# Will this change to a Trainium2 kernel pass its check?

The kernel runs 3 model parts in a row (tinystar, lstm, stablelm) on the 8 cores of one Trainium2 chip. It is written with Tile and Bass and kept as a source tree under src/, which a build step joins into one file. The check builds it, runs it in the instruction-level simulator with the race detector on, and compares the outputs with a reference. The source before the change passes.

## The change

~~~diff
--- a/src/duet.py
+++ b/src/duet.py
@@ -35,9 +35,6 @@
         return lambda s: cell.drive(s, self.arena, self.ls, i, quarters, step)
     def second_drive(self, s):
         self.drive(0, range(4), (1,))(s)
-    def shift(self, s):
-        for n in (1, 2):
-            heads.shift(s, self.arena, self.c, self.sl, n, 3 + n)
     def fold(self, n):
         return lambda s: heads.fold(s, self.sl, n)
     def warm(self, n, bank=5):
@@ -64,6 +61,8 @@
         heads.rotate(s, self.sl)
     def queries(self, s):
         heads.spread(s, self.arena, self.c, self.sl, self.decode)
+    def new_scores(self, s):
+        heads.new_scores(s, self.arena, self.sl)
     def scores(self, g):
         return lambda s: self.decode.scores(s, g)
     def rows(self, *groups):
@@ -83,37 +82,44 @@
     def finished(self, half):
         return lambda s: self.decode.finish(s, half)
     def ahead(self):
-        return {0: {FORGET: (self.shift, self.fold(1))}, 2: {FORGET: (self.own_rows(1),), IN: (self.first_rows(1),)}}
+        return {0: {FORGET: (self.warm(6),)}, 2: {FORGET: (self.own_rows(1),), IN: (self.first_rows(1),)}}
     def turned(self, s):
         heads.turned(s, self.arena, self.c, self.sl)
     def pieces(self):
         low, high, y0, y1 = (0, 1), (2, 3), list(self.outputs.y0.values()), self.outputs.y1
         return (
-            (self.second_drive, self.pump(3), self.drive(1, low), self.warm(2), self.turn(6)),
-            (self.drive(1, high), self.own_inputs, self.pump(3), self.drive(2, low), self.own_rows(0), self.first_rows(0), self.warm(4, 7), self.decode.prepare,
-             self.turn(6)),
-            (self.pump(2), self.drive(2, high), self.drive(3, low + high), self.fold(2)),
-            (self.pump(3), self.turned, self.qkv(0), self.qkv(1), self.stored(*y0[:2])),
-            (self.own_columns, self.pump(3), self.rotate, self.qkv(2), self.queries, self.scores(0), self.rows(0)),
-            (self.pump(3), self.scores(1), self.own_rows(2), self.weigh(0), self.scores(2), self.rows(1), self.spread(0), self.weigh(1), self.stored(*y0[2:4])),
-            (self.pump(2), self.scores(3), self.rows(2), self.mixed(0), self.rows(3), self.weigh(2), self.spread(1), self.own_rows(3)),
-            (self.mixed(1), self.taken(0), self.finished(0), self.weigh(3), self.spread(2), self.mixed(2), self.spread(3), self.mixed(3), self.own_rows(4, 5),
-             self.stored(*y0[4:], y1[0])),
+            (self.second_drive, self.pump(3), self.drive(1, low), self.turn(6)),
+            (self.drive(1, high), self.own_inputs, self.pump(3), self.drive(2, low), self.own_rows(0), self.first_rows(0), self.warm(3, 7), self.decode.prepare,
+             self.turn(3)),
+            (self.pump(2), self.drive(2, high), self.drive(3, low + high), self.turn(3)),
+            (self.pump(3), self.turned, self.fold(2), self.qkv(0), self.qkv(1)),
+            (self.own_columns, self.pump(2), self.qkv(2), self.rotate, self.own_rows(2), self.queries, self.scores(0), self.pump(1), self.rows(0), self.new_scores, self.scores(1),
+             self.weigh(0)),
+            (self.pump(3), self.scores(2), self.rows(1), self.weigh(1), self.spread(0), self.rows(2), self.scores(3), self.weigh(2), self.mixed(0), self.rows(3),
+             self.spread(1), self.weigh(3)),
+            (self.pump(2), self.mixed(1), self.spread(2), self.taken(0), self.mixed(2), self.spread(3), self.finished(0), self.mixed(3), self.taken(1),
+             self.finished(1)),
+            (self.own_rows(3, 4, 5), self.stored(*y0, y1[0])),
         )
     def sends(self):
         ls, sl, out = self.ls, self.sl, self.outputs
         first = lambda n, *rows: [lambda: self.exchange.to_first(*(out.rows(ls, i) for i in rows), kept=[out.tokens(ls, n)])]
         store = lambda *ns: [lambda: out.store_tokens(*ns)]
-        behind = (first(0), first(1), [], first(2) + store(0, 1), first(3, 0), first(4) + store(2, 3), first(5),
-                  store(4, 5) + [lambda: out.store_rows(0)])
-        return [([lambda: self.exchange.gather(sl.x[:], ls.first[:])] if n == 2 else [], b) for n, b in enumerate(behind)]
+        mixes = [lambda h=h: self.exchange.gather(sl.mixall[h][:].rearrange("p r u b -> p r (u b)"), sl.mixt[h][:].rearrange("p u b -> p (u b)"))
+                 for h in range(2)]
+        ahead = {2: [lambda: self.exchange.gather(sl.x[:], ls.first[:])], 7: mixes[:1]}
+        behind = (first(0), first(1), [], first(2), first(3, 0), first(4), first(5), mixes[1:] + store(*range(6)) + [lambda: out.store_rows(0)])
+        return [(ahead.get(n, []), b) for n, b in enumerate(behind)]
     def run(self, outputs):
         self.outputs = outputs
         lanes, arena, c, ls, sl, ahead = self.lanes, self.arena, self.c, self.ls, self.sl, self.ahead()
         start.send_inputs(ls, self.exchange)
         with Section(lanes, "start_state") as s:
             start.start_state(s, arena, c, ls)
+            for n in (1, 2):
+                heads.shift(s, arena, c, sl, n, 1 + n)
             c.table(s, Act.Exp)
+            heads.fold(s, sl, 1)
         for n, (pieces, sends) in enumerate(zip(self.pieces(), self.sends())):
             steps.run(lanes, arena, c, ls, n, self.stream, self.exchange, pieces, sends, ahead.get(n, {}))
             if n == 2:
@@ -122,18 +128,14 @@
                 norm.power(lanes, c, sl, self.exchange.cc.last_trigger)
                 with Section(lanes, "centre") as s:
                     heads.centre(s, sl)
-        with Section(lanes, "mix") as s:
-            self.taken(1)(s)
-            self.finished(1)(s)
+        for half in range(2):
+            output.run(lanes, arena, sl, half)
+        with Section(lanes, "rows") as s:
             self.own_rows(6, 7)(s)
-        for half in range(2):
-            self.exchange.gather(sl.mixall[half][:].rearrange("p r u b -> p r (u b)"), sl.mixt[half][:].rearrange("p u b -> p (u b)"))
-        output.run(lanes, arena, sl, 0)
-        output.run(lanes, arena, sl, 1)
         rows = [outputs.rows(ls, i) for i in (1, 2, 3)]
         last = [(sl.y2all[half][part], sl.y2[half][part], lambda r, half=half, part=part: sl.y2all[half][part, r, :], range(8))
                 for half, part in enumerate((slice(0, 64), slice(64, 128)))]
-        self.exchange.to_first(*rows[:2], last[0], rows[2], last[1], settle=ls.y0[:])
+        self.exchange.to_first(*rows[:2], *last, rows[2], settle=ls.y0[:])
         for i in (1, 2, 3):
             outputs.store_rows(i)
         for half in range(2):
--- a/src/stablelm/attend.py
+++ b/src/stablelm/attend.py
@@ -2,7 +2,7 @@
 from src.common.types import P, Act, Alu, Axis
 from src.stablelm.config import CHUNK, E, HEADS, OWN, PARTS, PER, SCALE
 from src.stablelm.heads import regroup
-SCORES = MIX = (2, 3, 0, 1)
+SCORES, MIX = (2, 3, 2, 3), (0, 1, 2, 3)
 class Decode:
     def __init__(self, nc, arena, c, p):
         self.nc, self.arena, self.c, self.p = nc, arena, c, p
@@ -86,7 +86,7 @@
             s.done(lane, p.stat, p.weights, p.back, p.px[g])
     def mix(self, s, g):
         nc, p, bank = self.nc, self.p, MIX[g]
-        s.claim(s.pe, bank)
+        s.claim(s.pe, bank, ("gates", bank // 2))
         self.follow(s, s.pe, "spread", g)
         ps = self.arena.bank(bank)[:, 0:8 * PER]
         for b in range(g * PER, (g + 1) * PER):
@@ -120,12 +120,12 @@
         rows = slice(half * 64, half * 64 + 64)
         for g in (2 * half, 2 * half + 1):
             self.follow(s, s.pe, "taken", g)
-        s.claim(s.pe, 2 + half)
-        ps = self.arena.bank(2 + half)[rows, 0:OWN]
+        s.claim(s.pe, half)
+        ps = self.arena.bank(half)[rows, 0:OWN]
         for h in range(HEADS):
             last = nc.tensor.matmul(ps[:, h * E:(h + 1) * E], lhsT=p.m1[:, h, rows], rhs=p.stack[:], start=h == 0, stop=h == 3, skip_group_check=True)
         n = s.pe.mark(last)
-        s.done(s.pe, self.arena.pairs[1])
+        s.done(s.pe, self.arena.pairs[0])
         heads = lambda t: t.rearrange("p (h e) -> p h e", e=E)
         new = heads(p.qkv[rows, 2 * OWN:])
         s.claim(s.dve, "qkv")
@@ -134,7 +134,7 @@
         s.dve.wait_self()
         s.dve.wait(s.pe, n)
         n = s.dve.mark(nc.vector.tensor_tensor(p.mixb[rows, :], p.mix32[rows, :], ps, Alu.add))
-        s.done(s.dve, self.arena.pairs[1])
+        s.done(s.dve, self.arena.pairs[0])
         s.claim(s.pe, 7)
         s.pe.wait(s.dve, n)
         out = self.arena.bank16(7)[:, 0:P]
--- a/src/stablelm/heads.py
+++ b/src/stablelm/heads.py
@@ -108,8 +108,11 @@
         s.give(6, lane, moves.copy_after(s, lane, p.qx[rows, :, h, :], src, (s.pe, n)))
         decode.note(s, lane, "queries")
         s.done(lane, p.qx, arena.pairs[3])
+    s.done(s.pe, p.qd, c.ident, arena.pairs[3])
+def new_scores(s, arena, p):
     s.claim(s.pe, 7)
     s.dve.wait_self()
     s.give(7, s.dve, regroup(s, p, arena.bank(7), p.stat[:, 7, :], p.stat[:, 0, :], 0))
-    s.done(s.pe, p.qd, c.ident, arena.pairs[3])
+    s.done(s.pe, arena.pairs[3])
+    s.done(s.dve, arena.pairs[3])
 
--- a/src/stablelm/plan.py
+++ b/src/stablelm/plan.py
@@ -50,7 +50,7 @@
         self.px = [dead.take(f"sl_px{g}", [P, 2, 8, PER], BF16) for g in range(GROUPS)]
         self.conv = dead.take("sl_conv", [P, 2, P], F32)
         assert dead.at <= arena.region("const", skip=11 * KB).at
-        late = arena.region("act", skip=16 * KB)
+        late = arena.region("act", skip=34 * KB)
         self.mixb = late.take("sl_mixb", [P, OWN], BF16)
         self.mixt = [late.take(f"sl_mixt{i}", [P, 2, P // 2], BF16) for i in range(2)]
         self.y2 = [late.take(f"sl_y2{i}", [P, OWN], BF16) for i in range(2)]
~~~

## Review

This read of src/duet.py is to show how the pieces stand before the change and which of them use banks and tiles.

~~~text
$ cat -n src/duet.py | sed -n '1,80p'
1	from src.common import norm
2	from src.common.order import Section
3	from src.common.types import Act
4	from src.common.warm import warm
5	from src.lstm import cell, project, start, steps
6	from src.lstm.config import FORGET, IN
7	from src.stablelm import attend, heads, load, output
8	class Early:
9	    def __init__(self, lanes, arena, c, ls, sl, keys, ins, vectors):
10	        self.arena, self.c, self.ls, self.sl, self.keys, self.ins, self.lane = arena, c, ls, sl, keys, ins, vectors
11	    def vectors(self, s):
12	        load.small(s, self.ins, self.sl, self.lane)
13	    def columns(self, s):
14	        load.columns(s, self.arena, self.c, self.sl, 4)
15	    def hidden(self, s):
16	        self.keys.turn(s, 20)
17	    def wait(self, s):
18	        heads.shift(s, self.arena, self.c, self.sl, 0, 4)
19	        heads.fold(s, self.sl, 0)
20	    def hand_over(self, s, ready):
21	        start.turned(s, self.arena, self.c, self.ls, ready)
22	class Duet:
23	    def __init__(self, lanes, arena, c, ls, sl, keys, stream, exchange):
24	        self.lanes, self.arena, self.c, self.ls, self.sl, self.stream, self.exchange = lanes, arena, c, ls, sl, stream, exchange
25	        self.keys, self.decode, self.own = keys, attend.Decode(lanes.nc, arena, c, sl), lanes.dma()
26	    def turn(self, n):
27	        return lambda s: self.keys.turn(s, n)
28	    def pump(self, n, behind=False):
29	        def piece(s):
30	            if behind:
31	                s.sp.wait(s.dve, s.dve.n)
32	            self.stream.pump(s, n)
33	        return piece
34	    def drive(self, i, quarters, step=(0, 1)):
35	        return lambda s: cell.drive(s, self.arena, self.ls, i, quarters, step)
36	    def second_drive(self, s):
37	        self.drive(0, range(4), (1,))(s)
38	    def shift(self, s):
39	        for n in (1, 2):
40	            heads.shift(s, self.arena, self.c, self.sl, n, 3 + n)
41	    def fold(self, n):
42	        return lambda s: heads.fold(s, self.sl, n)
43	    def warm(self, n, bank=5):
44	        def piece(s):
45	            warm(s, self.arena, bank, self.c.ident[:], self.ls.w_back[:, 0, :], n)
46	            s.done(s.pe, self.c.ident)
47	        return piece
48	    def stored(self, *tensors):
49	        return lambda s: s.hold(s.dve, s.stated, *tensors)
50	    def own_inputs(self, s):
51	        project.own_columns(s, self.c, self.ls, s.dve)
52	    def own_rows(self, *steps):
53	        def piece(s):
54	            for n in steps:
55	                project.rows(s, self.arena, self.c, self.ls, n, 7, s.act)
56	        return piece
57	    def first_rows(self, n):
58	        return lambda s: project.first_rows(s, self.arena, self.ls, n, 6)
59	    def own_columns(self, s):
60	        load.own_input(s, self.c, self.sl, self.own)
61	    def qkv(self, part):
62	        return lambda s: heads.project(s, self.arena, self.c, self.sl, part)
63	    def rotate(self, s):
64	        heads.rotate(s, self.sl)
65	    def queries(self, s):
66	        heads.spread(s, self.arena, self.c, self.sl, self.decode)
67	    def scores(self, g):
68	        return lambda s: self.decode.scores(s, g)
69	    def rows(self, *groups):
70	        return lambda s: self.decode.rows(s, *groups)
71	    def weigh(self, g):
72	        return lambda s: self.decode.weigh(s, g)
73	    def spread(self, g):
74	        return lambda s: self.decode.spread(s, g)
75	    def mixed(self, g):
76	        return lambda s: self.decode.mix(s, g)
77	    def taken(self, half):
78	        def piece(s):
79	            self.decode.take(s, 2 * half)
80	            self.decode.take(s, 2 * half + 1)
~~~

Hazards in view from the change: banks shared by scores, mix and gates; the skip of 34 KB in the act region; fold order; the gather order. This read asks how Decode claims and releases banks.

~~~text
$ cat -n src/stablelm/attend.py | sed -n '1,80p'
1	from src.common import moves
2	from src.common.types import P, Act, Alu, Axis
3	from src.stablelm.config import CHUNK, E, HEADS, OWN, PARTS, PER, SCALE
4	from src.stablelm.heads import regroup
5	SCORES = MIX = (2, 3, 0, 1)
6	class Decode:
7	    def __init__(self, nc, arena, c, p):
8	        self.nc, self.arena, self.c, self.p = nc, arena, c, p
9	        self.counts = {}
10	    def note(self, s, lane, *key):
11	        self.counts.setdefault((s, *key), []).append((lane, lane.n))
12	    def follow(self, s, lane, *key):
13	        for other, n in self.counts.get((s, *key), ()):
14	            lane.wait(other, n)
15	    def prepare(self, s):
16	        for t in (self.p.qx, *self.p.px):
17	            out = t[:].rearrange("p a b c -> p (a b c)").rearrange("p (a n) -> p a n", n=2 * P)
18	            zero = self.c.ones[:].unsqueeze(1).to_broadcast([P, out.shape[1], 2 * P])
19	            s.act.mark(self.nc.scalar.activation(out, zero, Act.Copy, scale=0.0))
20	        s.done(s.act, self.p.qx, self.c.ones, *self.p.px)
21	    def scores(self, s, g):
22	        nc, p, bank = self.nc, self.p, SCORES[g]
23	        s.claim(s.pe, bank, ("gates", bank // 2))
24	        ps = self.arena.bank(bank)[:, 0:P].rearrange("p (h b) -> p h b", b=PER)
25	        for keys in p.keys[PARTS * g:PARTS * (g + 1)]:
26	            s.claim(s.pe, ("turned", keys.name))
27	        self.follow(s, s.pe, "queries")
28	        for b in range(g * PER, (g + 1) * PER):
29	            keys = p.keys[b // CHUNK]
30	            for t in range(2):
31	                last = nc.tensor.matmul(ps[:, :, b % PER], lhsT=keys[:, b % CHUNK, :, t], rhs=p.qx[:, t, :, b], start=b % PER + t == 0,
32	                                        stop=b % PER + t == PER, skip_group_check=True)
33	        s.pe.mark(last)
34	        self.note(s, s.pe, "scored", g)
35	        for keys in p.keys[PARTS * g:PARTS * (g + 1)]:
36	            s.give(keys.name, s.pe)
37	        s.done(s.pe, p.qx, self.arena.pairs[bank // 2], *p.keys[PARTS * g:PARTS * (g + 1)])
38	    def turned_scores(self, g):
39	        return self.arena.bank(SCORES[g])[:, P:2 * P]
40	    def rows(self, s, *groups):
41	        p, counts = self.p, []
42	        for g in groups:
43	            self.follow(s, s.act, "scored", g)
44	            counts.append(moves.copy(s, s.act, p.scores[:, g, :], self.arena.bank(SCORES[g])[:, 0:P]))
45	            s.done(s.act, p.scores, self.arena.pairs[SCORES[g] // 2])
46	        for g, n in zip(groups, counts):
47	            s.pe.wait(s.act, n)
48	            s.pe.mark(self.nc.tensor.transpose(self.turned_scores(g), p.scores[:, g, :], self.c.ident32[:]))
49	            self.note(s, s.pe, "rows", g)
50	            s.done(s.pe, p.scores, self.arena.pairs[SCORES[g] // 2], self.c.ident32)
51	    def weigh(self, s, g):
52	        nc, p, pair = self.nc, self.p, self.arena.pairs[SCORES[g] // 2]
53	        col = lambda i: p.stat[:, i, g:g + 1]
54	        self.follow(s, s.dve, "rows", g)
55	        s.dve.mark(nc.vector.reduce_max(col(1), self.turned_scores(g), axis=Axis.X))
56	        s.dve.wait_self()
57	        n = s.dve.mark(nc.vector.tensor_scalar(col(1), col(1), col(0), -SCALE, Alu.max, Alu.mult))
58	        s.act.wait(s.dve, n)
59	        s.act.mark(nc.scalar.activation(p.weights[:, g, :], self.turned_scores(g), Act.Exp, bias=col(1), scale=SCALE, accum_out=col(3)))
60	        s.act.mark(nc.scalar.activation(col(2), col(0), Act.Exp, bias=col(1), scale=SCALE))
61	        s.give(SCORES[g], s.act)
62	        self.note(s, s.act, "weighed", g)
63	        s.done(s.dve, p.stat, pair)
64	        s.done(s.act, p.stat, p.weights, pair)
65	    def spread(self, s, g):
66	        nc, p = self.nc, self.p
67	        col = lambda i: p.stat[:, i, g:g + 1]
68	        self.follow(s, s.dve, "weighed", g)
69	        s.dve.mark(nc.vector.tensor_tensor(col(4), col(3), col(2), Alu.add))
70	        s.dve.wait_self()
71	        s.dve.mark(nc.vector.reciprocal(col(4), col(4)))
72	        s.dve.wait_self()
73	        s.dve.mark(nc.vector.tensor_scalar(p.weights[:, g, :], p.weights[:, g, :], col(4), None, Alu.mult))
74	        s.dve.mark(nc.vector.tensor_tensor(col(5), col(2), col(4), Alu.mult))
75	        s.dve.wait_self()
76	        s.dve.mark(nc.vector.transpose(p.back[:, g, :], p.weights[:, g, :]))
77	        s.dve.wait_self()
78	        src = p.back[:, g, :].rearrange("p (r s b) -> p r s b", r=2, s=2)
79	        out = p.px[g][:].rearrange("p r (h s) b -> p h r s b", s=2)
80	        s.act.wait(s.dve, s.dve.n)
~~~

This read asks how mix, take and finish claim and release banks, and which engine reads each tile.

~~~text
$ cat -n src/stablelm/attend.py | sed -n '80,150p'
80	        s.act.wait(s.dve, s.dve.n)
81	        for h in range(HEADS):
82	            rows = slice(h * PER, (h + 1) * PER)
83	            moves.copy(s, s.dve if h < 2 else s.act, out[rows, h], src[rows])
84	        for lane in (s.act, s.dve):
85	            self.note(s, lane, "spread", g)
86	            s.done(lane, p.stat, p.weights, p.back, p.px[g])
87	    def mix(self, s, g):
88	        nc, p, bank = self.nc, self.p, MIX[g]
89	        s.claim(s.pe, bank)
90	        self.follow(s, s.pe, "spread", g)
91	        ps = self.arena.bank(bank)[:, 0:8 * PER]
92	        for b in range(g * PER, (g + 1) * PER):
93	            values, at = p.values[b // CHUNK], b % PER * 8
94	            s.arrived(s.pe, values)
95	            for pair in range(2):
96	                last = nc.tensor.matmul(ps[:, at:at + 8], lhsT=values[:, b % CHUNK, pair * P:(pair + 1) * P], rhs=p.px[g][:, pair, :, b % PER],
97	                                        start=at == 0 and pair == 0, stop=b % PER == PER - 1 and pair == 1, skip_group_check=True)
98	        s.pe.mark(last)
99	        self.note(s, s.pe, "mixed", g)
100	        s.done(s.pe, p.px[g], self.arena.pairs[bank // 2], *p.values[PARTS * g:PARTS * (g + 1)])
101	    def take(self, s, g):
102	        p, pair = self.p, self.arena.pairs[MIX[g] // 2]
103	        src = self.arena.bank(MIX[g])[:, 0:8 * PER].rearrange("p (b h s) -> p s h b", h=HEADS, s=2)
104	        for t, lane in enumerate((s.act, s.dve)):
105	            rows = slice(t * E, (t + 1) * E)
106	            self.follow(s, lane, "mixed", g)
107	            moves.copy(s, lane, p.m1[rows, :, g * PER:(g + 1) * PER], src[rows, t])
108	            self.note(s, lane, "taken", g)
109	            s.give(MIX[g], lane)
110	            s.done(lane, p.m1, pair)
111	    def new_weights(self, s, half):
112	        rows = slice(half * 64, half * 64 + 64)
113	        for g in (2 * half, 2 * half + 1):
114	            self.follow(s, s.dve, "spread", g)
115	        s.dve.wait_self()
116	        s.claim(s.pe, 6)
117	        s.give(6, s.dve, regroup(s, self.p, self.arena.bank(6), self.p.stat[:, 5, :], self.p.stat[:, 6, :], half, rows))
118	    def finish(self, s, half):
119	        nc, p = self.nc, self.p
120	        rows = slice(half * 64, half * 64 + 64)
121	        for g in (2 * half, 2 * half + 1):
122	            self.follow(s, s.pe, "taken", g)
123	        s.claim(s.pe, 2 + half)
124	        ps = self.arena.bank(2 + half)[rows, 0:OWN]
125	        for h in range(HEADS):
126	            last = nc.tensor.matmul(ps[:, h * E:(h + 1) * E], lhsT=p.m1[:, h, rows], rhs=p.stack[:], start=h == 0, stop=h == 3, skip_group_check=True)
127	        n = s.pe.mark(last)
128	        s.done(s.pe, self.arena.pairs[1])
129	        heads = lambda t: t.rearrange("p (h e) -> p h e", e=E)
130	        new = heads(p.qkv[rows, 2 * OWN:])
131	        s.claim(s.dve, "qkv")
132	        s.dve.wait_self()
133	        s.dve.mark(nc.vector.tensor_tensor(heads(p.mix32[rows, :]), new, p.stat[rows, 6, :].unsqueeze(2).to_broadcast([64, HEADS, E]), Alu.mult))
134	        s.dve.wait_self()
135	        s.dve.wait(s.pe, n)
136	        n = s.dve.mark(nc.vector.tensor_tensor(p.mixb[rows, :], p.mix32[rows, :], ps, Alu.add))
137	        s.done(s.dve, self.arena.pairs[1])
138	        s.claim(s.pe, 7)
139	        s.pe.wait(s.dve, n)
140	        out = self.arena.bank16(7)[:, 0:P]
141	        n = moves.turn(s, self.c, out, [p.mixb[rows, u * P:(u + 1) * P] for u in range(2)], rows)
142	        s.give(7, s.dve, moves.copy_after(s, s.dve, p.mixt[half][:].rearrange("p u b -> p (u b)"), out, (s.pe, n)))
143	        s.done(s.pe, p.m1, p.stack, p.mixb, self.c.ident, self.arena.pairs[3])
144	        s.alone(self.c, s.dve, p.mixt[half])
145	        s.done(s.dve, p.mix32, p.mixb, p.stat, p.qkv, self.arena.pairs[3])
~~~

This read asks how shift, fold, centre, turned, project and rotate in heads order their reads and writes.

~~~text
$ cat -n src/stablelm/heads.py | sed -n '1,80p'
1	from src.common import moves, norm
2	from src.common.types import Act, P, Alu, Axis
3	from src.stablelm.config import BATCH, E, EPS, GROUPS, HEADS, KT, OWN, PER, ROT
4	TURNED = (range(0, 5), range(5, 8))
5	def statistics(s, p):
6	    norm.finish_stats(s, p, EPS, p.x, norm.beside(p.x[:]))
7	def centre(s, p):
8	    out, x = p.xn[:].rearrange("p (r n) -> p r n", n=P), norm.features(p.x[:])
9	    ready = [norm.centre(s, out[:, 4 * h:4 * h + 4], x[:, 4 * h:4 * h + 4], p) for h in range(2)]
10	    s.done(s.dve, p.mv, p.rstd, p.xn, p.x)
11	    return max(ready)
12	def turned(s, arena, c, p):
13	    for h, lane in enumerate((s.dve, s.act)):
14	        tiles = TURNED[h]
15	        s.claim(s.pe, 6 + h)
16	        n = moves.turn(s, c, arena.bank16(6 + h), [p.xn[:, k * P:(k + 1) * P] for k in tiles])
17	        out = p.ht[:, tiles[0]:tiles[-1] + 1, :].rearrange("p k b -> p (k b)")
18	        moves.copy_after(s, lane, out, arena.bank16(6 + h)[:, 0:len(tiles) * P], (s.pe, n))
19	        s.give(6 + h, lane)
20	        s.give(("ht", h), lane)
21	        s.done(lane, p.ht, arena.pairs[3])
22	    s.done(s.pe, p.xn, c.ident, arena.pairs[3])
23	def shift(s, arena, c, p, n, bank):
24	    nc, w = s.lanes.nc, p.w[n]
25	    ps = arena.bank(bank)[:, 0:2]
26	    s.claim(s.pe, bank)
27	    s.arrived(s.pe, w)
28	    for h in range(2):
29	        for k in range(KT):
30	            last = nc.tensor.matmul(ps[:, h:h + 1], lhsT=w[:, k, h * P:(h + 1) * P], rhs=p.shift[:, k:k + 1], start=k + h == 0, stop=k + h == KT,
31	                                    skip_group_check=True)
32	    s.give(w.name, s.pe, s.pe.mark(last))
33	    s.dve.wait(s.pe, s.pe.n)
34	    col = p.shifted[:, 2 * n:2 * n + 2]
35	    s.give(bank, s.dve, moves.copy(s, s.dve, col, ps))
36	    s.dve.wait_self()
37	    for h in range(2):
38	        out = p.bias[:, n * OWN + h * P:n * OWN + (h + 1) * P]
39	        s.dve.mark(nc.vector.scalar_tensor_tensor(out, c.ident[:], col[:, h:h + 1], out, Alu.mult, Alu.add))
40	    s.done(s.pe, w, p.shift, arena.pairs[bank // 2])
41	    s.done(s.dve, p.bias, p.shifted, c.ident, arena.pairs[bank // 2])
42	def fold(s, p, n):
43	    nc, w = s.lanes.nc, p.w[n]
44	    s.claim(s.act, w.name)
45	    for k in range(KT // 2):
46	        s.dve.wait(s.act, s.act.mark(nc.scalar.activation(w[:, k, :], w[:, k, :], Act.Identity, scale=p.gain[:, k:k + 1])))
47	        high = p.gain[:, KT // 2 + k:KT // 2 + k + 1]
48	        s.dve.mark(nc.vector.scalar_tensor_tensor(w[:, k, :], w[:, KT // 2 + k, :], high, w[:, k, :], Alu.mult, Alu.add))
49	    for lane in (s.act, s.dve):
50	        s.done(lane, w, p.gain)
51	def project(s, arena, c, p, n):
52	    nc = s.lanes.nc
53	    bank, cols = 6 + n % 2, slice(n * OWN, (n + 1) * OWN)
54	    s.claim(s.pe, bank)
55	    ps = arena.bank(bank)[:, 0:OWN]
56	    for h in range(2):
57	        s.claim(s.pe, ("ht", h))
58	        for k in TURNED[h]:
59	            nc.tensor.matmul(ps, lhsT=p.ht[:, k, :], rhs=p.w[n][:, k, :], start=k == 0, stop=False)
60	    k = s.pe.mark(nc.tensor.matmul(ps, lhsT=c.ones[:, 0:P], rhs=p.bias[:, cols], start=False, stop=True))
61	    s.give(p.w[n].name, s.pe, k)
62	    lane = s.dve if n % 2 else s.act
63	    s.give(bank, lane, moves.copy_after(s, lane, p.qkv[:, cols], ps, (s.pe, k)))
64	    s.give("qkv", lane)
65	    s.hand(s.pe, p.ht)
66	    s.done(s.pe, p.w[n], p.bias, c.ones, arena.pairs[3])
67	    s.done(lane, p.qkv, arena.pairs[3])
68	def rotate(s, p):
69	    nc = s.lanes.nc
70	    x = p.qkv[:, 0:2 * OWN].rearrange("p (h t r) -> p h t r", h=2 * HEADS, r=ROT)[:, :, 0:2, :]
71	    a, b = (p.rot[:, i, :].rearrange("p (h t r) -> p h t r", t=2, r=ROT) for i in range(2))
72	    s.claim(s.dve, "qkv")
73	    s.dve.wait_self()
74	    s.dve.mark(nc.vector.tensor_tensor(a, x, p.cs[:, 0:2, :].unsqueeze(1).to_broadcast([P, 2 * HEADS, 2, ROT]), Alu.mult))
75	    for t in range(2):
76	        one = p.cs[:, 2 + t:3 + t, :].to_broadcast([P, 2 * HEADS, ROT])
77	        s.dve.mark(nc.vector.tensor_tensor(b[:, :, t, :], x[:, :, 1 - t, :], one, Alu.mult))
78	    s.dve.wait_self()
79	    n = s.dve.mark(nc.vector.tensor_tensor(x, a, b, Alu.add))
80	    s.dve.wait_self()
~~~

This read asks what lies in the act region and where the late tiles are placed.

~~~text
$ cat -n src/stablelm/plan.py | sed -n '1,75p'
1	from src.common.types import BF16, F32, P
2	from src.common.norm import STATS
3	from src.stablelm.config import BATCH, CHUNK, GROUPS, HALF, HEADS, KT, OWN, PER, ROT, RUN
4	KB = 1024
5	VALUES = (("ring", 9 * KB), ("ring", 18 * KB), ("ring", 27 * KB), ("ring", 36 * KB), ("raw", 0), ("ring", 0), ("keys", 0), ("keys", 8 * KB))
6	class Plan:
7	    def __init__(self, arena):
8	        const = arena.region("const", skip=14 * KB + 512)
9	        self.rows = const.take("sl_rows", [2 * KT, P], BF16)
10	        self.gain = const.take("sl_gain", [P, KT], F32)
11	        self.shift = const.take("sl_shift", [P, KT], BF16)
12	        self.shifted = const.take("sl_shifted", [P, 6], F32)
13	        self.bias = const.take("sl_bias", [P, 3 * OWN], BF16)
14	        self.cs16 = const.take("sl_cs16", [P, 4, ROT], BF16)
15	        self.cs = const.take("sl_cs", [P, 4, ROT], F32)
16	        self.stack = const.take("sl_stack", [P, OWN // HEADS], BF16)
17	        self.place = const.take("sl_place", [P, PER], F32)
18	        self.quarter = const.take("sl_quarter", [P, GROUPS], F32)
19	        self.w = [arena.region("ring", skip=skip * KB).take(f"sl_w{n}", [P, KT, OWN], BF16) for n, skip in (("q", 0), ("k", 45), ("v", 54))]
20	        self.w_o = arena.region("ring", skip=45 * KB).take("sl_w_o", [P, KT, OWN], BF16)
21	        keys = arena.region("keys")
22	        self.keys = [keys.take(f"sl_k{i}", [P, CHUNK, P, 2], BF16) for i in range(BATCH // CHUNK)]
23	        keys = arena.region("keys", skip=P)
24	        self.raw = [keys.take(f"sl_raw{i}", [P, CHUNK, RUN], BF16) for i in range(BATCH // CHUNK)]
25	        places = [(name, skip + at) for name, skip in VALUES for at in (0, 4 * KB)]
26	        self.values = [arena.region(name, skip=skip).take(f"sl_v{i}", [P, CHUNK, RUN], BF16) for i, (name, skip) in enumerate(places)]
27	        early = arena.region("act")
28	        self.x = early.take("sl_x", [P, 8, P // 2 + STATS], F32)
29	        self.xown = early.take("sl_xown", [P, OWN], BF16)
30	        self.mv = early.take("sl_mv", [P, 2], F32)
31	        self.rstd = early.take("sl_rstd", [P, 1], F32)
32	        self.stat = early.take("sl_stat", [P, 8, GROUPS], F32)
33	        early = arena.region("act", skip=26112)
34	        self.ht = early.take("sl_ht", [P, KT // 2, P], BF16)
35	        self.m1 = early.take("sl_m1", [P, HEADS, P], BF16)
36	        self.mix32 = early.take("sl_mix32", [P, OWN], F32)
37	        early = arena.region("act", skip=26112 + 4 * KB)
38	        self.qkv = early.take("sl_qkv", [P, 3 * OWN], F32)
39	        self.rot = early.take("sl_rot", [P, 2, 8 * 2 * ROT], F32)
40	        self.qd = early.take("sl_qd", [P, OWN], BF16)
41	        self.qx = early.take("sl_qx", [P, 2, HEADS, BATCH], BF16)
42	        assert early.at <= arena.region("act", skip=36 * KB).at
43	        late = arena.region("act", skip=8 * KB)
44	        self.y2all = [late.take(f"sl_y2all{i}", [P, 8, OWN], BF16) for i in range(2)]
45	        self.xn = arena.region("act", skip=43904).take("sl_xn", [P, HALF], BF16)
46	        dead = arena.region("const", skip=2 * KB)
47	        self.scores = dead.take("sl_scores", [P, GROUPS, P], F32)
48	        self.back = dead.take("sl_back", [P, GROUPS, P], BF16)
49	        self.weights = dead.take("sl_weights", [P, GROUPS, P], BF16)
50	        self.px = [dead.take(f"sl_px{g}", [P, 2, 8, PER], BF16) for g in range(GROUPS)]
51	        self.conv = dead.take("sl_conv", [P, 2, P], F32)
52	        assert dead.at <= arena.region("const", skip=11 * KB).at
53	        late = arena.region("act", skip=16 * KB)
54	        self.mixb = late.take("sl_mixb", [P, OWN], BF16)
55	        self.mixt = [late.take(f"sl_mixt{i}", [P, 2, P // 2], BF16) for i in range(2)]
56	        self.y2 = [late.take(f"sl_y2{i}", [P, OWN], BF16) for i in range(2)]
57	        late = arena.region("act", skip=3 * KB)
58	        self.mixall = [late.take(f"sl_mixall{i}", [P, 8, 2, P // 2], BF16) for i in range(2)]
~~~

duet.py imports Section from src.common.order. This read asks what claim, done, give and hold mean in terms of waits.

~~~text
$ cat -n src/common/order.py | sed -n '1,80p'
1	class Lane:
2	    def __init__(self, engine, sem):
3	        self.engine, self.sem, self.n, self.seen = engine, sem, 0, {}
4	    def mark(self, inst, by=1):
5	        inst.then_inc(self.sem, by)
6	        self.n += by
7	        return self.n
8	    def wait(self, other, n):
9	        if n > self.seen.get(other, 0):
10	            self.engine.wait_ge(other.sem, n)
11	            self.seen[other] = n
12	    def wait_self(self):
13	        self.wait(self, self.n)
14	class Lanes:
15	    def __init__(self, tc, dmas):
16	        nc = tc.nc
17	        self.tc, self.nc = tc, nc
18	        self.spare = [tc.alloc_semaphore(f"dma{i}") for i in range(dmas)]
19	        self.pe = Lane(nc.tensor, tc.alloc_semaphore("lane_pe"))
20	        self.act = Lane(nc.scalar, tc.alloc_semaphore("lane_act"))
21	        self.dve = Lane(nc.vector, tc.alloc_semaphore("lane_dve"))
22	        self.pool = Lane(nc.gpsimd, tc.alloc_semaphore("lane_pool"))
23	        self.sp = Lane(nc.sync, None)
24	        self.dmas = []
25	    def dma(self):
26	        lane = Lane(None, self.spare.pop(0))
27	        self.dmas.append(lane)
28	        return lane
29	class Section:
30	    def __init__(self, lanes, name):
31	        self.lanes, self.name, self.keys, self.credits, self.arrivals = lanes, name, {}, {}, {}
32	        self.ends, self.hands, self.banks = {}, [], {}
33	        self.pe, self.act, self.dve, self.pool, self.sp = lanes.pe, lanes.act, lanes.dve, lanes.pool, lanes.sp
34	    def _all(self):
35	        return [self.pe, self.act, self.dve, self.pool, self.sp, *self.lanes.dmas]
36	    def __enter__(self):
37	        for lane in self._all():
38	            lane.n, lane.seen = 0, {}
39	        self.guard = self.lanes.tc.tile_critical(name=self.name, done=self.keys)
40	        self.guard.__enter__()
41	        return self
42	    def done(self, lane, *tensors):
43	        self.banks.update({(lane, t.name): (lane.n, t) for t in tensors if t.name.startswith("banks")})
44	        self.ends.setdefault(lane, {}).update((t.name, t) for t in tensors if not t.name.startswith("banks"))
45	    def hand(self, lane, *tensors, skip=0):
46	        self.hands.append((lane, lane.n + skip, tensors))
47	    def alone(self, c, lane, *tensors):
48	        self.hand(lane, *tensors)
49	        lane.mark(lane.engine.copy(c.spark[:], c.minus_half[:]) if lane is self.act else lane.engine.engine_nop())
50	    def hold(self, lane, n, *tensors):
51	        self.hands.append((lane, n, tensors))
52	        self.early(self.sp, *tensors)
53	    def early(self, lane, *tensors):
54	        lane.engine.clobber_nop([lane.engine.lower_ap(t[:]) for t in tensors])
55	    def give(self, what, lane, n=None):
56	        self.credits.setdefault(what, []).append((lane, lane.n if n is None else n))
57	    def claim(self, lane, *what):
58	        for one in what:
59	            for other, n in self.credits.pop(one, ()):
60	                lane.wait(other, n)
61	    def arrived(self, lane, tensor):
62	        for dma, n in self.arrivals.get(tensor.name, ()):
63	            lane.wait(dma, n)
64	    def load(self, lane, out, in_, *tensors, engine=None, run=None):
65	        cap = {"max_dma_last_dim": run} if run else {}
66	        n = lane.mark((engine or self.lanes.nc.sync).dma_start(out=out, in_=in_, **cap), 16)
67	        if tensors:
68	            self.done(lane, *tensors)
69	        return n
70	    def __exit__(self, *args):
71	        if args[0] is None:
72	            for (lane, _), (n, bank) in self.banks.items():
73	                self.keys.setdefault((lane.sem, n), []).append(bank[:])
74	            for lane, n, tensors in self.hands:
75	                self.keys.setdefault((lane.sem, min(n, lane.n)), []).extend(t[:] for t in tensors)
76	            for lane in self._all():
77	                if lane.n:
78	                    self.keys.setdefault((lane.sem, lane.n), []).extend(t[:] for t in self.ends.get(lane, {}).values())
79	        return self.guard.__exit__(*args)
~~~

order.py shows claims clear per-section credits, counts restart per section, and arrivals live in one section. This read asks how steps.run orders pieces, gates, ahead and sends.

~~~text
$ cat -n src/lstm/steps.py | sed -n '1,31p'
1	from src.common.order import Section
2	from src.lstm import cell
3	def run(lanes, arena, c, p, n, stream, exchange, pieces, sends, ahead):
4	    i, t = divmod(n, 2)
5	    with Section(lanes, f"step{n}") as s:
6	        s.early(s.pe, arena.pairs[cell.PAIR[i]])
7	        s.early(s.act, p.gate, p.prod, arena.pairs[cell.PAIR[i]])
8	        s.early(s.dve, p.gate, p.prod, *p.cell, p.send[t])
9	        state = p.state[n - 1] if n else p.h0t
10	        if n == 0:
11	            for q in cell.ORDER:
12	                cell.back(s, arena, p, 0, 0, q, state)
13	        def add(q):
14	            for piece in ahead.get(q, ()):
15	                piece(s)
16	            if n == 0:
17	                cell.drive(s, arena, p, 0, (q,), (0,))
18	                return s.pe.n
19	            return s.pe.mark(cell.back(s, arena, p, i, t, q, state))
20	        cell.advance(s, arena, p, i, t, add)
21	        s.give(p.w_back.name, s.pe)
22	        s.done(s.pe, p.w_back, state, arena.pairs[cell.PAIR[i]])
23	        s.stated = s.dve.n
24	        stream.behind(s, s.dve, s.stated)
25	        for piece in pieces:
26	            piece(s)
27	    for send in sends[0]:
28	        send()
29	    exchange.gather(p.state[n][:], p.send[t][:])
30	    for send in sends[1]:
31	        send()
~~~

This read asks which banks the cell drives fill, which credits it gives under the gates keys, and what it waits for.

~~~text
$ cat -n src/lstm/cell.py | sed -n '1,61p'
1	from src.common.types import P, Act, Alu
2	from src.lstm.config import CELL, FORGET, FT, IN, KT, OUT, SEQS
3	PAIR = (0, 1, 0, 2)
4	ORDER = (FORGET, IN, CELL, OUT)
5	def gate(arena, i, t, q):
6	    bank = t if q in (FORGET, CELL) else 1 - t
7	    return arena.bank(2 * PAIR[i] + bank)[:, q * SEQS:(q + 1) * SEQS]
8	def inner(q):
9	    return 1.0 if q == CELL else 0.5
10	def fold(s, p):
11	    both = p.w_in[:, 0:2, :]
12	    s.dve.mark(s.lanes.nc.vector.tensor_tensor(both, both, p.w_in[:, FT:KT, :], Alu.add))
13	    s.hand(s.dve, p.w_in)
14	def drive(s, arena, p, i, quarters, steps=(0, 1)):
15	    nc = s.lanes.nc
16	    s.claim(s.pe, ("gates", PAIR[i]))
17	    for q in quarters:
18	        for t in steps:
19	            out = gate(arena, i, t, q)
20	            for k in range(FT):
21	                last = nc.tensor.matmul(out, lhsT=p.w_in[:, k, q * P:(q + 1) * P], rhs=p.inputs(2 * i + t, k), start=i > 0 and q == IN and k == 0,
22	                                        stop=False, skip_group_check=True)
23	    s.pe.mark(last)
24	    s.done(s.pe, p.w_in, *(p.xt[min(2 * i + t, 1)] for t in steps), arena.pairs[PAIR[i]])
25	def back(s, arena, p, i, t, q, state):
26	    for k in range(KT):
27	        last = s.lanes.nc.tensor.matmul(gate(arena, i, t, q), lhsT=p.w_back[:, k, q * P:(q + 1) * P], rhs=state[:, k, :],
28	                                        start=i + t == 0 and q in (FORGET, IN) and k == 0, stop=k == KT - 1, skip_group_check=True)
29	    return last
30	def advance(s, arena, p, i, t, add):
31	    nc = s.lanes.nc
32	    old, new = p.cell[t], p.cell[1 - t]
33	    over = {CELL: FORGET, OUT: IN}
34	    read = {}
35	    for q in ORDER:
36	        if q in over:
37	            s.pe.wait(s.act, read[over[q]])
38	        s.act.wait(s.pe, add(q))
39	        read[q] = s.act.mark(nc.scalar.activation(p.gate[:, q, :], gate(arena, i, t, q), Act.Tanh, bias=p.b_gate[:, q:q + 1], scale=inner(q)))
40	        if q == IN:
41	            s.dve.wait(s.act, read[FORGET])
42	            s.dve.mark(nc.vector.scalar_tensor_tensor(p.prod[:, 1, :], p.gate[:, FORGET, :], 1.0, old[:], Alu.add, Alu.mult))
43	        if q == CELL:
44	            s.dve.wait(s.act, read[q])
45	            s.dve.mark(nc.vector.scalar_tensor_tensor(p.prod[:, 0, :], p.gate[:, IN, :], 1.0, p.gate[:, q, :], Alu.add, Alu.mult))
46	            s.dve.wait_self()
47	            summed = s.dve.mark(nc.vector.tensor_tensor(p.prod[:, 1, :], p.prod[:, 0, :], p.prod[:, 1, :], Alu.add))
48	    s.give(("gates", PAIR[i]), s.act)
49	    s.done(s.act, arena.pairs[PAIR[i]])
50	    s.act.wait(s.dve, summed)
51	    n = s.act.mark(nc.scalar.activation(p.prod[:, 0, :], p.prod[:, 1, :], Act.Tanh, scale=0.5))
52	    s.dve.wait(s.act, read[OUT])
53	    s.dve.mark(nc.vector.tensor_scalar(p.gate[:, OUT, :], p.gate[:, OUT, :], 0.5, 0.5, Alu.mult, Alu.add))
54	    s.dve.wait_self()
55	    s.dve.mark(nc.vector.tensor_scalar(new[:], p.prod[:, 1, :], 0.5, None, Alu.mult))
56	    s.dve.wait(s.act, n)
57	    s.hand(s.act, p.gate, p.prod)
58	    s.done(s.act, p.b_gate)
59	    s.dve.mark(nc.vector.tensor_tensor(p.send[t][:], p.gate[:, OUT, :], p.prod[:, 0, :], Alu.mult))
60	    s.hand(s.dve, p.send[t])
61	    s.hand(s.dve, p.gate, p.prod, *p.cell, skip=1)
~~~

warm(6) now writes bank 5 in step 0 with no other user of that pair there. This read asks whether warm marks or releases the bank.

~~~text
$ cat -n src/common/warm.py | sed -n '1,7p'
1	def warm(s, arena, bank, lhs, rhs, n):
2	    s.claim(s.pe, bank, ("gates", bank // 2))
3	    for _ in range(n):
4	        last = s.lanes.nc.tensor.matmul(arena.bank(bank), lhsT=lhs, rhs=rhs, start=True, stop=True)
5	    if n:
6	        s.pe.mark(last)
7	        s.done(s.pe, arena.pairs[bank // 2])
~~~

warm.py line 7 releases its pair, so the bank is tracked. This grep asks which page tells how a critical section releases tiles, how overlapping tensors are ordered, and whether granularity is a byte range or a tensor.

~~~text
$ grep -rnE 'critical|overlap|clobber' docs
(library or docs, not printed)
~~~

The grep pointed to docs/trainium-docs/programming-models/02-tile.md, lines 118 to 154, on critical sections and aliases. This read asks how sections treat aliased tensors.

~~~text
$ cat -n docs/trainium-docs/programming-models/02-tile.md | sed -n '118,190p'
(library or docs, not printed)
~~~

The page says that, outside a section's body and at its edges, Tile orders accesses to tensors that alloc_sbuf_tensor_at placed on shared bytes under different names. Those lines name no byte granularity inside a body. The placement of mixb, mixt and y2 at skip 34 KB against qd and qx needs ROT, BATCH and HEADS. This grep asks for the sizes in the stablelm configuration file.

~~~text
$ grep -rnE . src/stablelm/config.py
1:BATCH, D, HEADS, E, PAST = 128, 2048, 4, 64, 128
2:HALF = D // 2
3:KT = D // 128
4:OWN = HEADS * E
5:RUN = 4 * E
6:GROUPS, PER = 4, 32
7:CHUNK = 8
8:PARTS = PER // CHUNK
9:ROT = 8
10:EPS = 1e-6
11:SCALE = 0.125
~~~

The last read showed BATCH 128, OWN 256 and ROT 8, so mixb, mixt and y2 cover qx exactly. Does the changed kernel pass the check?

## Verdict

1. Placement: 26112 + 4096 + 3072 (qkv) + 1024 (rot) + 512 (qd) = 34816 = 34 KB, so mixb, mixt and y2 (512 + 2 x 256 + 2 x 512 = 2048) lie on qx. scores(3) reads qx in step 5, finish writes mixb in step 6; qx is released at attend.py line 37, and per the Tile page accesses to tensors placed with alloc_sbuf_tensor_at on shared bytes under different names are ordered at the edges of sections.
2. Score banks: scores(2) and scores(3) reuse banks 2 and 3. weigh(0) ends in step 4, so Tile orders bank 2; weigh(1) gives bank 3 in step 5 (line 61) before scores(3) claims it.
3. Mix banks: mix(0) reuses gate bank 0 in step 5; its new claim meets cell.py line 48. Banks 2 and 3 follow weigh(2) and weigh(3) of step 5. finish claims banks 0 and 1, given by take (line 109), and bank 7, given at line 142.
4. Shifts on banks 2 and 3 in start_state and warm on bank 5 release their pairs (heads.py 40 to 41, warm.py 7). fold claims its weight.
5. new_scores waits on itself, and weigh(0) reads column 0 on DVE behind its own wait_self (attend.py line 56) and on ACT behind the wait on DVE (line 58).
6. Turns: 20 + 6 + 3 + 3 = 32. Pumps remain 19.
7. The gathers keep their number; mixt[0] is written in step 6. Nothing found fires.

Forecast: passes.

## The check

~~~text
tile_stack_tinystar_lstm_stablelm.py: 35 modules, 1800 lines
Relative error of output 0 in the simulator: 4.566e-03
Relative error of output 1 in the simulator: 4.889e-03
Relative error of output 2 in the simulator: 6.002e-03
1 passed
~~~

## What the pass rests on

The check passed, so no hazard fired, though it does not show why. The score banks now repeat as 2, 3, 2, 3, and the piece order in step 5 puts rows(1) ahead of scores(3). Does the run fail when scores(3) goes ahead of rows(1)?

SCORES now gives groups 1 and 3 the same bank 3. Group 1 is scored in step 4, and rows(1) copies columns 0 to 127 of that bank on ACT in step 5. The PE wait on that copy, in rows at attend.py line 47, stands ahead of scores(3) because of the piece order. With scores(3) ahead of rows(1), PE refills the same columns with no wait on the ACT copy, and that copy has no wait on the refill either, so the two accesses should race.

~~~diff
--- a/src/duet.py
+++ b/src/duet.py
@@ -95,7 +95,7 @@
             (self.pump(3), self.turned, self.fold(2), self.qkv(0), self.qkv(1)),
             (self.own_columns, self.pump(2), self.qkv(2), self.rotate, self.own_rows(2), self.queries, self.scores(0), self.pump(1), self.rows(0), self.new_scores, self.scores(1),
              self.weigh(0)),
-            (self.pump(3), self.scores(2), self.rows(1), self.weigh(1), self.spread(0), self.rows(2), self.scores(3), self.weigh(2), self.mixed(0), self.rows(3),
+            (self.pump(3), self.scores(2), self.scores(3), self.rows(1), self.weigh(1), self.spread(0), self.rows(2), self.weigh(2), self.mixed(0), self.rows(3),
              self.spread(1), self.weigh(3)),
             (self.pump(2), self.mixed(1), self.spread(2), self.taken(0), self.mixed(2), self.spread(3), self.finished(0), self.mixed(3), self.taken(1),
              self.finished(1)),
~~~

Data race: the race detector should report a RaceCondition in step 5 on banks23, between the PE matmuls of scores(3) and the ACT copy of rows(1) from bank 3.

~~~text
tile_stack_tinystar_lstm_stablelm.py: 35 modules, 1800 lines
E   concourse.bass_interp.WorkerRaceCondition: Worker process crashed during simulation: 1 (exit code 1), 2 (exit code 1), 3 (exit code 1), 4 (exit code 1), 5 (exit code 1), 6 (exit code 1), 7 (exit code 1), 8 (exit code 1)
E   Worker 1 raised bass_rust.PsumBankConflict: PSUM bank conflict (core 0): PE WRITE(banks23) and the earlier Activation READ(banks23) both use PSUM bank 3, partitions 0-31, and nothing orders them: the earlier instruction is Activation instruction #238 and engine PE is only synchronized with Activation instructions through #234. Two engines may not access one 2048-byte PSUM bank within the same 32-partition quadrant at the same time, reads included and whether or not their bytes overlap (here partitions 0-127 on Activation and 0-127 on PE): the bank is one single-ported RAM per partition and the hardware does not arbitrate. On trn2 the NEFF runs to completion and NRT reports TRAINIUM_NC_ERROR_TYPE_PSUM_COLLISION (NRT_EXEC_COMPLETED_WITH_ERR, code 1004), a colliding read can return corrupted data and a colliding Activation or DVE write is mostly dropped; measured for every pairing of a PE write, an Activation read or write and a DVE read or write in one block, clean across quadrants and across banks. Order the two with a semaphore wait, or put them on different banks. (neuron-cc's s
E   Prior Instruction I-4469 : ACT TensorCopy wait:S[DMAHOSTGEN1_88]>=64 out=[dt.float32@timed_kernel/sl_scores_256_set+128:[[512, 128], [1, 128]]] in=[dt.float32@banks23_set+512:[[1024, 128], [1, 128]]]  update:S[lane_act]++1 layer=timed_kernel
E   Current Instruction I-4405 :  PE Matmult wait:S[dma8]>=256 out=[dt.float32@banks23_set+512:[[1024, 128], [32, 4]]] in=[dt.bfloat16@timed_kernel/sl_qx_252_set+96:[[1024, 128], [128, 4]], dt.bfloat16@timed_kernel/sl_k12_205_set:[[2048, 128], [2, 128]]] start_tensor_calc=True stop_tensor_calc=False tile_size=(128, 128) tile_position=(0, 0)  layer=timed_kernel
E   Prior READ AP: PhysicalAccessPattern(ap=[[1024, 128], [1, 128]], offset=512, dtype=dt.float32, dynamic_ap_info=None, memref='banks23', memsetref='banks23_set', shape_register=None, bass_ap=None)
E   Current WRITE AP: PhysicalAccessPattern(ap=[[1024, 128], [32, 4]], offset=512, dtype=dt.float32, dynamic_ap_info=None, memref='banks23', memsetref='banks23_set', shape_register=None, bass_ap=None)
E   Prior Instruction Traceback:
E     File "test_sim_stack_tinystar_lstm_stablelm.py", line 1161, in test_tile_stack_tinystar_lstm_stablelm
E       _rtest()
E     File "test_sim_stack_tinystar_lstm_stablelm.py", line 867, in test_tile_stack_tinystar_lstm_stablelm
E       _ret = tile_stack_tinystar_lstm_stablelm_kernel(tc, ins, outs)
E     File "src/main.py:10, in tile_stack_tinystar_lstm_stablelm_kernel
E       schedule__run(tc, ins, outs)
E     File "src/schedule.py:50, in schedule__run
E       duet__Duet(lanes, arena, c, ls, sl, keys, stream, exchange).run(outputs)
E     File "src/duet.py:124, in run
E       lstm_steps__run(lanes, arena, c, ls, n, self.stream, self.exchange, pieces, sends, ahead.get(n, {}))
E     File "src/lstm/steps.py:26, in lstm_steps__run
E       piece(s)
E     File "src/duet.py:69, in <lambda>
E       return lambda s: self.decode.rows(s, *groups)
E     File "src/stablelm/attend.py:44, in rows
E       counts.append(common_moves__copy(s, s.act, p.scores[:, g, :], self.arena.bank(stablelm_attend__SCORES[g])[:, 0:common_types__P]))
E     File "src/common/moves.py:11, in common_moves__copy
E       return lane.mark((nc.scalar.copy if lane is s.act else nc.vector.tensor_copy)(out, in_))
E   Current Instruction Traceback:
E     File "test_sim_stack_tinystar_lstm_stablelm.py", line 1161, in test_tile_stack_tinystar_lstm_stablelm
E       _rtest()
E     File "test_sim_stack_tinystar_lstm_stablelm.py", line 867, in test_tile_stack_tinystar_lstm_stablelm
E       _ret = tile_stack_tinystar_lstm_stablelm_kernel(tc, ins, outs)
E     File "src/main.py:10, in tile_stack_tinystar_lstm_stablelm_kernel
E       schedule__run(tc, ins, outs)
E     File "src/schedule.py:50, in schedule__run
E       duet__Duet(lanes, arena, c, ls, sl, keys, stream, exchange).run(outputs)
E     File "src/duet.py:124, in run
E       lstm_steps__run(lanes, arena, c, ls, n, self.stream, self.exchange, pieces, sends, ahead.get(n, {}))
E     File "src/lstm/steps.py:26, in lstm_steps__run
E       piece(s)
E     File "src/duet.py:67, in <lambda>
E       return lambda s: self.decode.scores(s, g)
E     File "src/stablelm/attend.py:31, in scores
E       last = nc.tensor.matmul(ps[:, :, b % stablelm_config__PER], lhsT=keys[:, b % stablelm_config__CHUNK, :, t], rhs=p.qx[:, t, :, b], start=b % stablelm_config__PER + t == 0,
E   (The other workers' errors are in this exception's `raised`, and on stderr.)
1 failed
~~~

## Why

In src/stablelm/attend.py the change gives score groups 1 and 3 the same bank, 3. In step 5 of src/duet.py, scores(3) stands behind rows(1), and rows makes PE wait for the ACT copy out of the bank. The changed kernel passed; with scores(3) moved ahead of rows(1) and weigh(1), it failed on PE writing bank 3 against the ACT copy in rows. The runs do not isolate this wait from the claim on weigh(1)'s credit.

The forecast for the moved piece named the right pair of accesses but expected RaceCondition; worker 1 raised PsumBankConflict.

In these runs, refilling a score bank held where PE was ordered behind the bank's earlier ACT reads, and failed where nothing ordered it behind one.

Read before the verdict: src/duet.py:1-80, src/stablelm/attend.py:1-80, src/stablelm/attend.py:80-150, src/stablelm/heads.py:1-80, src/stablelm/plan.py:1-75, src/common/order.py:1-80, src/lstm/steps.py:1-31, src/lstm/cell.py:1-61, src/common/warm.py:1-7, docs/trainium-docs/programming-models/02-tile.md:118-190.
